# Will this change to a Trainium2 kernel pass its check?

The kernel runs 3 model parts in a row (tinystar, lstm, stablelm) on the 8 cores of one Trainium2 chip. It is written with Tile and Bass and kept as a source tree under src/, which a build step joins into one file. The check builds it, runs it in the instruction-level simulator with the race detector on, and compares the outputs with a reference. The source before the change passes.

## The change

~~~diff
--- a/src/duet.py
+++ b/src/duet.py
@@ -59,8 +59,8 @@
             (self.drive(1, high), self.own_inputs, self.columns, self.pump(3), self.drive(2, low), self.turn(2), self.decode.prepare),
             (self.product(0), self.drive(2, (2,)), self.first_rows, self.pump(2), self.drive(2, (3,)), self.turned_rows(0), self.turn(4)),
             (self.statistics, self.pump(3), self.drive(3, (0, 1, 2)), self.turn(2)),
-            (self.own_columns, self.pump(2), self.qkv(0), self.drive(3, (3,))),
-            (self.pump(2), self.qkv(1), self.product(1), self.rotate),
+            (self.own_columns, self.pump(3), self.qkv(0), self.drive(3, (3,))),
+            (self.pump(3), self.qkv(1), self.product(1), self.rotate),
             (self.queries, self.scores(0), self.pump(3), self.turned_rows(1), self.scores(1), self.rows(0, 1), self.weigh(0), self.weigh(1)),
             (self.pump(6), self.scores(2), self.scores(3), self.rows(2, 3), self.spread(0), self.spread(1), self.weigh(2), self.weigh(3),
              self.qkv(2), self.mixed(0), self.mixed(1), self.spread(2), self.spread(3), self.product(2)),
--- a/src/schedule.py
+++ b/src/schedule.py
@@ -32,7 +32,7 @@
     for slot, loads in ((0, w_q), (1, w_k), (6, (c0, *w_v))):
         for load in loads:
             load.over(slots[slot])
-    return [*first, *second[:3], w_back, w_in, h0a, h0b, b_in, w_own, *second[3:], c0, b_row, *keys[:12], *w_q, *w_k, *keys[12:],
+    return [*first, *second[:3], w_back, w_in, h0a, h0b, b_in, w_own, *second[3:], c0, b_row, *keys[:12], *w_q, *keys[12:], *w_k,
             *values[:8], *w_v, *values[8:], *w_o]
 def run(tc, ins, outs):
     nc = tc.nc
--- a/src/tinystar/layers.py
+++ b/src/tinystar/layers.py
@@ -3,16 +3,16 @@
 def run(lanes, arena, c, p, stream, exchange, ins, vectors, rows, y, tail, keys):
     gap = start.run(lanes, arena, c, p, stream, ins, vectors, (*p.rows, *rows))
     for l in range(LAYERS):
-        project.run(lanes, arena, c, p, l, stream, (1, 0)[l])
+        project.run(lanes, arena, c, p, l)
         exchange.gather(p.kvall[l][:], p.kv[:])
         if l == 0:
-            start.later(lanes, arena, c, p, ins, gap, vectors)
-        attend.run(lanes, arena, c, p, l, stream, (13, 14)[l])
+            start.later(lanes, arena, c, p, gap)
+        attend.run(lanes, arena, c, p, l, stream, (14, 16)[l])
         if l == 0:
             start.second_vectors(lanes, arena, c, p)
             lanes.nc.gpsimd.memset(p.qt[E:E + 1, :, :], 0.0)
         if l == 0:
-            ffn.run(lanes, arena, c, p, l, stream, exchange, (1, 2, 1))
+            ffn.run(lanes, arena, c, p, l, stream, exchange, (1, 1, 0))
         else:
-            ffn.run(lanes, arena, c, p, l, stream, exchange, (2, 2, 0), y, tail, lambda s: keys.turn(s, 14))
+            ffn.run(lanes, arena, c, p, l, stream, exchange, (2, 0, 0), y, tail, lambda s: keys.turn(s, 14))
 
--- a/src/tinystar/load.py
+++ b/src/tinystar/load.py
@@ -48,7 +48,7 @@
     up = view("tinystar_w_up")
     down = ins["tinystar_w_down"][l, :, :].rearrange("(b p k) n -> b p k n", p=P, k=KT)
     w_o = ins["tinystar_w_o"][l, :, :].rearrange("(u k e) n -> u e k n", u=2, e=E)
-    loads = [p.slots.load(view("tinystar_w_q"), LONG), p.slots.halves(w_o[0], w_o[1], LONG if l else RUN)]
+    loads = [p.slots.load(view("tinystar_w_q"), LONG), p.slots.halves(w_o[0], w_o[1], LONG)]
     run = RUN if l else LONG
     return loads + [p.slots.load(up[:, :, b * D:(b + 1) * D], run) for b in range(BLOCKS)] + [p.slots.load(down[b], run) for b in range(BLOCKS)]
 def loads(ins, p, l):
--- a/src/tinystar/project.py
+++ b/src/tinystar/project.py
@@ -29,7 +29,7 @@
     s.done(s.dve, arena.pairs[0])
     s.done(s.pe, p.wkv[l], arena.pairs[0])
 def queries(s, arena, p, l, w, tiles):
-    nc, counts = s.lanes.nc, []
+    nc = s.lanes.nc
     for n in range(HEADS // 2):
         out = arena.bank(2 + n)[:, 0:P]
         s.claim(s.pe, 2 + n)
@@ -45,12 +45,10 @@
                 lane.mark(nc.scalar.activation(dst, src, Act.Identity, bias=bias, scale=SCALE))
             s.give(2 + n, lane)
             s.done(lane, arena.pairs[1 + n // 2])
-        counts.append(ready)
     s.done(s.pe, p.ht, *arena.pairs[1:])
     s.done(s.dve, p.qt, p.vec[l])
     s.done(s.act, p.qt, p.vec[l])
-    return counts
-def run(lanes, arena, c, p, l, stream, loads):
+def run(lanes, arena, c, p, l):
     norm.power(lanes, c, p)
     with Section(lanes, f"project{l}") as s:
         tiles = normed(s, arena, c, p, l, G_A, B_A)
@@ -58,12 +56,10 @@
         keys_values(s, arena, p, l, tiles)
         s.done(s.pe, p.xn, c.ident)
         w = p.slots.take()
-        counts = queries(s, arena, p, l, w, tiles)
+        queries(s, arena, p, l, w, tiles)
         warm(s, arena, 1, c.ident[:], w[:, 0, 0:512], 7)
         p.slots.free(s, w)
         c.table(s, Act.Exp)
-        s.sp.wait(s.pe, counts[2])
-        stream.pump(s, loads)
         s.done(s.dve, p.ht, p.rstd)
         s.done(s.act, p.ht)
 
--- a/src/tinystar/start.py
+++ b/src/tinystar/start.py
@@ -48,13 +48,13 @@
         load.first_columns(s, arena, c, p, 0, 4, vectors)
         s.done(s.pe, arena.pairs[2], c.ident)
         s.done(s.dve, arena.pairs[2])
-    return gap
-def later(lanes, arena, c, p, ins, gap, vectors):
-    with Section(lanes, "masks") as s:
-        masks(s, arena, c, p, gap)
         load.other_vectors(s, ins, p, 0, vectors)
         load.first_vectors(s, ins, p, 1, vectors)
         load.other_vectors(s, ins, p, 1, vectors)
+    return gap
+def later(lanes, arena, c, p, gap):
+    with Section(lanes, "masks") as s:
+        masks(s, arena, c, p, gap)
         s.done(s.pe, p.mask, c.ident)
 def second_vectors(lanes, arena, c, p):
     with Section(lanes, "vectors") as s:
~~~

## Review

The diff moves other_vectors for both layers and first_vectors for layer 1 from later, inside the masks section, to the end of the start section in src/tinystar/start.py. This read asks what surrounds that hunk: which engine issues these loads, and what the start section has already claimed or finished.

~~~text
$ cat -n src/tinystar/start.py | sed -n '1,70p'
1	from src.common import moves, norm
2	from src.common.order import Section
3	from src.common.types import F32, P, Alu
4	from src.common.warm import warm
5	from src.tinystar import load
6	from src.tinystar.config import E, EPS, NEG, PARTS, ROWS
7	def gaps(nc, gap):
8	    for g in range(P // ROWS):
9	        nc.gpsimd.iota(gap[ROWS * g:ROWS * (g + 1), :], [[-128, 2], [-1, 8], [-8, 16]], base=0, channel_multiplier=8,
10	                       allow_small_or_imprecise_dtypes=True)
11	def rows_beyond(s, p):
12	    nc = s.lanes.nc
13	    s.dve.mark(nc.vector.memset(p.qt[E:P, :, :], 0.0))
14	    s.dve.mark(nc.vector.memset(p.kt[E:P, :, :], 1.0))
15	    s.dve.mark(nc.vector.memset(p.vt[:, :, E:], 1.0))
16	    s.done(s.dve, p.qt, p.kt, p.vt)
17	def masks(s, arena, c, p, gap):
18	    nc = s.lanes.nc
19	    s.dve.mark(nc.vector.tensor_scalar(gap[:], gap[:], c.core[:, 0:1], 0.0, Alu.add, Alu.is_ge))
20	    s.dve.wait_self()
21	    n = s.dve.mark(nc.vector.tensor_scalar(p.mask[:], gap[:], 1.0, -NEG, Alu.subtract, Alu.mult))
22	    s.pe.wait(s.dve, n)
23	    ps = arena.bank16(6)[:, 0:2 * P]
24	    n = moves.turn(s, c, ps, [p.mask[:, j * P:(j + 1) * P] for j in range(2)])
25	    moves.copy_after(s, s.act, p.maskt[:].rearrange("p j n -> p (j n)"), ps, (s.pe, n))
26	    s.done(s.dve, gap, p.mask, c.core)
27	    s.done(s.act, p.maskt, arena.pairs[3])
28	    s.done(s.pe, arena.pairs[3])
29	def run(lanes, arena, c, p, stream, ins, vectors, rows):
30	    nc = lanes.nc
31	    gap = arena.region("act", skip=36 * 1024).take("gap", [P, 2 * P], F32)
32	    gaps(nc, gap)
33	    for t in rows:
34	        nc.gpsimd.memset(t[:], 0.0)
35	    with Section(lanes, "start") as s:
36	        load.first_vectors(s, ins, p, 0, vectors, nc.scalar)
37	        stream.pump(s, 2)
38	        c.load_core(s)
39	        rows_beyond(s, p)
40	        s.pe.wait(s.dve, s.dve.n - 2)
41	        warm(s, arena, 0, c.ident[E:P, :], p.qt[E:P, 0, :], 8)
42	        s.done(s.pe, p.qt)
43	        norm.stats(s, [p.tokens[:, part] for part in PARTS], p, EPS)
44	        for part, x in zip(PARTS, p.x):
45	            moves.copy(s, s.act, x[:], p.tokens[:, part])
46	        s.done(s.act, p.tokens, *p.x)
47	        s.done(s.dve, p.tokens)
48	        load.first_columns(s, arena, c, p, 0, 4, vectors)
49	        s.done(s.pe, arena.pairs[2], c.ident)
50	        s.done(s.dve, arena.pairs[2])
51	    return gap
52	def later(lanes, arena, c, p, ins, gap, vectors):
53	    with Section(lanes, "masks") as s:
54	        masks(s, arena, c, p, gap)
55	        load.other_vectors(s, ins, p, 0, vectors)
56	        load.first_vectors(s, ins, p, 1, vectors)
57	        load.other_vectors(s, ins, p, 1, vectors)
58	        s.done(s.pe, p.mask, c.ident)
59	def second_vectors(lanes, arena, c, p):
60	    with Section(lanes, "vectors") as s:
61	        load.other_columns(s, p, 0)
62	        load.other_columns(s, p, 1)
63	        load.first_columns(s, arena, c, p, 1, 5, Arrived())
64	        s.done(s.pe, arena.pairs[2], c.ident)
65	        s.done(s.dve, arena.pairs[2])
66	class Arrived:
67	    n = 0
~~~

Lines 35-50 show first_vectors for layer 0 passing nc.scalar and first_columns being given the same vectors object; the issuing engine of other_vectors is not shown there. Following those calls from the hunk, this read of src/tinystar/load.py asks which tiles they write, which semaphore they increment, and which count first_columns waits for.

~~~text
$ cat -n src/tinystar/load.py | sed -n '1,75p'
1	import concourse.bass as bass
2	from src.common.stream import LONG, RUN, Load
3	from src.common.types import P, Alu
4	from src.tinystar.config import B_A, B_KV, B_M, B_Q, B_UP, BLOCKS, D, E, G_A, G_M, HEADS, KT, SCALE
5	def first(s, ins, c, p, lane):
6	    view = ins["tinystar_x"].rearrange("(i c) d -> i c d", c=8)[:, bass.ds(c.pid, 1), :]
7	    return s.load(lane, p.tokens[:], view.rearrange("i c d -> i (c d)"), p.tokens)
8	def key_value_weights(ins, p, l):
9	    view = lambda name: ins[name][l, :, :].rearrange("(p k) n -> p k n", k=KT)
10	    return Load(p.wkv[l], (p.wkv[l][:, :, 0:E], view("tinystar_w_k")), (p.wkv[l][:, :, E:P], view("tinystar_w_v")))
11	def first_vectors(s, ins, p, l, lane, engine=None):
12	    load = lambda out, in_: s.load(lane, out, in_, engine=engine)
13	    for at, name in ((G_A, "g_a"), (B_A, "b_a")):
14	        load(p.vec16[l][:, at:at + KT], ins["tinystar_" + name][l, :].rearrange("(p k) -> p k", k=KT))
15	    heads = ins["tinystar_b_q"][l, :].rearrange("(h e) -> h e", e=E)
16	    for h, name in enumerate(("b_k", "b_v")):
17	        cols = slice(h * E, (h + 1) * E)
18	        load(p.vrows[l][0:HEADS, cols], heads)
19	        load(p.vrows[l][HEADS:HEADS + 1, cols], ins["tinystar_" + name][l:l + 1, :])
20	    s.done(lane, p.vrows[l], p.vec16[l])
21	def other_vectors(s, ins, p, l, lane):
22	    load = lambda out, in_: s.load(lane, out, in_)
23	    for at, name in ((G_M, "g_m"), (B_M, "b_m")):
24	        load(p.other16[l][:, at - G_M:at - G_M + KT], ins["tinystar_" + name][l, :].rearrange("(p k) -> p k", k=KT))
25	    up = ins["tinystar_b_up"][l, :].rearrange("(b p k) -> p b k", p=P, k=KT)
26	    load(p.other16[l][:, B_UP - G_M:].rearrange("p (b k) -> p b k", k=KT), up)
27	    for h, name in enumerate(("b_o", "b_down")):
28	        load(p.rows[l][0:1, h * D:(h + 1) * D], ins["tinystar_" + name][l:l + 1, :])
29	    s.done(lane, p.rows[l], p.other16[l])
30	def first_columns(s, arena, c, p, l, bank, lane):
31	    nc = s.lanes.nc
32	    n = HEADS + 1
33	    ps = arena.bank16(bank)[:, 0:n]
34	    s.pe.wait(lane, lane.n)
35	    k = s.pe.mark(nc.tensor.transpose(ps, p.vrows[l][:], c.ident[0:n, 0:n]))
36	    s.done(s.pe, p.vrows[l])
37	    s.dve.wait(lane, lane.n)
38	    s.dve.mark(nc.vector.tensor_copy(p.vec[l][:, 0:G_M], p.vec16[l][:]))
39	    s.dve.wait(s.pe, k)
40	    s.dve.mark(nc.vector.tensor_scalar(p.vec[l][:, B_Q:B_KV], ps[:, 0:HEADS], SCALE, None, Alu.mult))
41	    s.dve.mark(nc.vector.tensor_copy(p.vec[l][:, B_KV:B_KV + 1], ps[:, HEADS:n]))
42	    s.done(s.dve, p.vec[l], p.vec16[l])
43	def other_columns(s, p, l):
44	    s.dve.mark(s.lanes.nc.vector.tensor_copy(p.vec[l][:, G_M:B_Q], p.other16[l][:]))
45	    s.done(s.dve, p.vec[l], p.other16[l])
46	def blocks(ins, p, l):
47	    view = lambda name: ins[name][l, :, :].rearrange("(p k) n -> p k n", k=KT)
48	    up = view("tinystar_w_up")
49	    down = ins["tinystar_w_down"][l, :, :].rearrange("(b p k) n -> b p k n", p=P, k=KT)
50	    w_o = ins["tinystar_w_o"][l, :, :].rearrange("(u k e) n -> u e k n", u=2, e=E)
51	    loads = [p.slots.load(view("tinystar_w_q"), LONG), p.slots.halves(w_o[0], w_o[1], LONG if l else RUN)]
52	    run = RUN if l else LONG
53	    return loads + [p.slots.load(up[:, :, b * D:(b + 1) * D], run) for b in range(BLOCKS)] + [p.slots.load(down[b], run) for b in range(BLOCKS)]
54	def loads(ins, p, l):
55	    return [key_value_weights(ins, p, l), *blocks(ins, p, l)]
~~~

Loads of first_vectors and other_vectors go to s.load on one lane, then s.done publishes vrows, vec16, rows and other16; other_columns at lines 43-45 has no wait of its own, and line 63 of start.py passes a lane with n equal 0. How do Section, imported from src/common/order.py, its load, done and wait order these?

~~~text
$ cat -n src/common/order.py | sed -n '1,80p'
1	class Lane:
2	    def __init__(self, engine, sem):
3	        self.engine, self.sem, self.n, self.seen = engine, sem, 0, {}
4	    def mark(self, inst, by=1):
5	        inst.then_inc(self.sem, by)
6	        self.n += by
7	        return self.n
8	    def wait(self, other, n):
9	        if n > self.seen.get(other, 0):
10	            self.engine.wait_ge(other.sem, n)
11	            self.seen[other] = n
12	    def wait_self(self):
13	        self.wait(self, self.n)
14	class Lanes:
15	    def __init__(self, tc, dmas):
16	        nc = tc.nc
17	        self.tc, self.nc = tc, nc
18	        self.spare = [tc.alloc_semaphore(f"dma{i}") for i in range(dmas)]
19	        self.pe = Lane(nc.tensor, tc.alloc_semaphore("lane_pe"))
20	        self.act = Lane(nc.scalar, tc.alloc_semaphore("lane_act"))
21	        self.dve = Lane(nc.vector, tc.alloc_semaphore("lane_dve"))
22	        self.pool = Lane(nc.gpsimd, tc.alloc_semaphore("lane_pool"))
23	        self.sp = Lane(nc.sync, None)
24	        self.dmas = []
25	    def dma(self):
26	        lane = Lane(None, self.spare.pop(0))
27	        self.dmas.append(lane)
28	        return lane
29	class Section:
30	    def __init__(self, lanes, name):
31	        self.lanes, self.name, self.keys, self.credits, self.arrivals = lanes, name, {}, {}, {}
32	        self.ends, self.hands, self.banks = {}, [], {}
33	        self.pe, self.act, self.dve, self.pool, self.sp = lanes.pe, lanes.act, lanes.dve, lanes.pool, lanes.sp
34	    def _all(self):
35	        return [self.pe, self.act, self.dve, self.pool, self.sp, *self.lanes.dmas]
36	    def __enter__(self):
37	        for lane in self._all():
38	            lane.n, lane.seen = 0, {}
39	        self.guard = self.lanes.tc.tile_critical(name=self.name, done=self.keys)
40	        self.guard.__enter__()
41	        return self
42	    def done(self, lane, *tensors):
43	        self.banks.update({(lane, t.name): (lane.n, t) for t in tensors if t.name.startswith("banks")})
44	        self.ends.setdefault(lane, {}).update((t.name, t) for t in tensors if not t.name.startswith("banks"))
45	    def hand(self, lane, *tensors, skip=0):
46	        self.hands.append((lane, lane.n + skip, tensors))
47	    def alone(self, c, lane, *tensors):
48	        self.hand(lane, *tensors)
49	        lane.mark(lane.engine.copy(c.spark[:], c.minus_half[:]) if lane is self.act else lane.engine.engine_nop())
50	    def early(self, lane, *tensors):
51	        lane.engine.clobber_nop([lane.engine.lower_ap(t[:]) for t in tensors])
52	    def give(self, what, lane, n=None):
53	        self.credits.setdefault(what, []).append((lane, lane.n if n is None else n))
54	    def claim(self, lane, *what):
55	        for one in what:
56	            for other, n in self.credits.pop(one, ()):
57	                lane.wait(other, n)
58	    def arrived(self, lane, tensor):
59	        for dma, n in self.arrivals.get(tensor.name, ()):
60	            lane.wait(dma, n)
61	    def load(self, lane, out, in_, *tensors, engine=None, run=None):
62	        cap = {"max_dma_last_dim": run} if run else {}
63	        n = lane.mark((engine or self.lanes.nc.sync).dma_start(out=out, in_=in_, **cap), 16)
64	        if tensors:
65	            self.done(lane, *tensors)
66	        return n
67	    def __exit__(self, *args):
68	        if args[0] is None:
69	            for (lane, _), (n, bank) in self.banks.items():
70	                self.keys.setdefault((lane.sem, n), []).append(bank[:])
71	            for lane, n, tensors in self.hands:
72	                self.keys.setdefault((lane.sem, min(n, lane.n)), []).extend(t[:] for t in tensors)
73	            for lane in self._all():
74	                if lane.n:
75	                    self.keys.setdefault((lane.sem, lane.n), []).extend(t[:] for t in self.ends.get(lane, {}).values())
76	        return self.guard.__exit__(*args)
~~~

order.py lines 4-13, 37-38 and 61-76 show one count per lane and section, waits on that semaphore's value, and done published at exit. Hazard A: vectors loads on sync reach the wait at load.py lines 34 and 37. Hazard B: placement of other16, rows and vrows. Hazard C: stream order and pump totals; hazard D: slots. Where are vectors and the loaded tiles made and used in src?

~~~text
$ grep -rnE 'vectors|other16|vrows|\.spare|lanes\.dma\(|Lanes\(' src
src/duet.py:8:    def __init__(self, lanes, arena, c, ls, sl, keys, stream, exchange, ins, vectors):
src/duet.py:11:        self.own, self.vectors, self.ins = lanes.dma(), vectors, ins
src/duet.py:80:            load.small(s, self.ins, sl, self.vectors)
src/tinystar/layers.py:3:def run(lanes, arena, c, p, stream, exchange, ins, vectors, rows, y, tail, keys):
src/tinystar/layers.py:4:    gap = start.run(lanes, arena, c, p, stream, ins, vectors, (*p.rows, *rows))
src/tinystar/layers.py:9:            start.later(lanes, arena, c, p, ins, gap, vectors)
src/tinystar/layers.py:12:            start.second_vectors(lanes, arena, c, p)
src/tinystar/start.py:29:def run(lanes, arena, c, p, stream, ins, vectors, rows):
src/tinystar/start.py:36:        load.first_vectors(s, ins, p, 0, vectors, nc.scalar)
src/tinystar/start.py:48:        load.first_columns(s, arena, c, p, 0, 4, vectors)
src/tinystar/start.py:52:def later(lanes, arena, c, p, ins, gap, vectors):
src/tinystar/start.py:55:        load.other_vectors(s, ins, p, 0, vectors)
src/tinystar/start.py:56:        load.first_vectors(s, ins, p, 1, vectors)
src/tinystar/start.py:57:        load.other_vectors(s, ins, p, 1, vectors)
src/tinystar/start.py:59:def second_vectors(lanes, arena, c, p):
src/tinystar/start.py:60:    with Section(lanes, "vectors") as s:
src/tinystar/plan.py:41:        self.vrows = [const.take(f"ts_vrows{l}", [VECTORS - B_Q, P], BF16) for l in range(LAYERS)]
src/tinystar/plan.py:43:        self.other16 = [const.take(f"ts_other16{l}", [P, B_Q - G_M], BF16) for l in range(LAYERS)]
src/tinystar/load.py:11:def first_vectors(s, ins, p, l, lane, engine=None):
src/tinystar/load.py:18:        load(p.vrows[l][0:HEADS, cols], heads)
src/tinystar/load.py:19:        load(p.vrows[l][HEADS:HEADS + 1, cols], ins["tinystar_" + name][l:l + 1, :])
src/tinystar/load.py:20:    s.done(lane, p.vrows[l], p.vec16[l])
src/tinystar/load.py:21:def other_vectors(s, ins, p, l, lane):
src/tinystar/load.py:24:        load(p.other16[l][:, at - G_M:at - G_M + KT], ins["tinystar_" + name][l, :].rearrange("(p k) -> p k", k=KT))
src/tinystar/load.py:26:    load(p.other16[l][:, B_UP - G_M:].rearrange("p (b k) -> p b k", k=KT), up)
src/tinystar/load.py:29:    s.done(lane, p.rows[l], p.other16[l])
src/tinystar/load.py:35:    k = s.pe.mark(nc.tensor.transpose(ps, p.vrows[l][:], c.ident[0:n, 0:n]))
src/tinystar/load.py:36:    s.done(s.pe, p.vrows[l])
src/tinystar/load.py:44:    s.dve.mark(s.lanes.nc.vector.tensor_copy(p.vec[l][:, G_M:B_Q], p.other16[l][:]))
src/tinystar/load.py:45:    s.done(s.dve, p.vec[l], p.other16[l])
src/schedule.py:39:    arena, lanes = Arena(nc), Lanes(tc, DMAS)
src/schedule.py:43:        tinystar_load.first(s, ins, c, ts, lanes.dma())
src/schedule.py:47:    keys, vectors = Keys(sl), lanes.dma()
src/schedule.py:51:        tinystar.run(lanes, arena, c, ts, stream, exchange, ins, vectors, (ls.b_in, sl.bias), ls.y0, hand_over, keys)
src/schedule.py:52:        Duet(lanes, arena, c, ls, sl, keys, stream, exchange, ins, vectors).run(outputs)
src/common/stream.py:32:        self.rings = [lanes.dma() for i in range(RING)]
src/common/order.py:18:        self.spare = [tc.alloc_semaphore(f"dma{i}") for i in range(dmas)]
src/common/order.py:26:        lane = Lane(None, self.spare.pop(0))
src/common/consts.py:16:        self.loaded = lanes.dma()
~~~

Each of the vectors calls shares the one lane that schedule.py line 47 makes, and plan.py lines 41 and 43 take vrows and other16 from const. Hazard A stands: start would have sixteen more loads on that semaphore around the waits of first_columns. Where does the library judge a wait that other increments can meet?

~~~text
$ grep -rnE '[Ss]emaphore race|sem(aphore)?_race|SemaphoreRace|ambiguous|race_detect|unordered (inc|sem)' lib/concourse
(library or docs, not printed)
~~~

That search pointed to lib/concourse/race_detector.pyi, with SemaphoreRace at line 42, but did not show its rule. For hazard A, what do the docs say of a semaphore wait that increments from several queues can reach?

~~~text
$ grep -rnE '(semaphore|increment).*(race|order|ambig|differen)|SemaphoreRace|race detector' docs
(library or docs, not printed)
~~~

The search pointed to docs 05-dma-engines.md line 147 (one DMA uses at most 16 engines, which finish independently, and each engine taking part adds one) and 02-tile.md lines 135 and 157 (sections: listed counts, entry waits); the race rule itself was not shown. For hazards C and D, from stream imported in load.py, what do pump, rings and slot loads wait for?

~~~text
$ cat -n src/common/stream.py | sed -n '1,80p'
1	RING = 10
2	RUN, LONG = 512, 1536
3	def split(out, in_, n):
4	    return [(out[:, i:i + n], in_[:, i:i + n]) for i in range(0, out.shape[1], n)]
5	class Load:
6	    def __init__(self, tensor, *copies, run=None):
7	        self.tensor, self.copies, self.names, self.run = tensor, copies, [tensor.name], run
8	    def over(self, *tensors):
9	        self.names += [t.name for t in tensors]
10	        return self
11	class Slots:
12	    def __init__(self, tensors):
13	        self.tensors, self.put, self.got = tensors, 0, 0
14	    def free(self, s, *tensors):
15	        s.hand(s.pe, *tensors)
16	        for t in tensors:
17	            s.give(t.name, s.pe)
18	    def load(self, view, run=RUN):
19	        self.put += 1
20	        t = self.tensors[(self.put - 1) % len(self.tensors)]
21	        return Load(t, *split(t[:], view, 1 if run == RUN else 2), run=run)
22	    def halves(self, low, high, run=RUN):
23	        load, n = self.load(low), 1 if run == RUN else 2
24	        half = load.tensor.shape[0] // 2
25	        return Load(load.tensor, *split(load.tensor[0:half], low, n), *split(load.tensor[half:], high, n), run=run)
26	    def take(self):
27	        self.got += 1
28	        return self.tensors[(self.got - 1) % len(self.tensors)]
29	class Stream:
30	    def __init__(self, lanes):
31	        self.lanes = lanes
32	        self.rings = [lanes.dma() for i in range(RING)]
33	        self.loads, self.sent = [], 0
34	    def add(self, loads):
35	        self.loads += loads
36	    def pump(self, s, n=1):
37	        for load in self.loads[self.sent:self.sent + n]:
38	            lane = self.rings[self.sent % RING]
39	            s.sp.wait(lane, lane.n)
40	            s.claim(s.sp, *load.names)
41	            for out, in_ in load.copies:
42	                s.load(lane, out, in_, run=load.run)
43	            s.hand(lane, load.tensor)
44	            s.arrivals.setdefault(load.tensor.name, []).append((lane, lane.n))
45	            self.sent += 1
~~~

For hazards B and C, from the hunk of src/schedule.py and its lines printed above: in what order are the loads queued, and what does over place them on?

~~~text
$ cat -n src/schedule.py | sed -n '1,60p'
1	from src.common.arena import Arena
2	from src.common.consts import Consts
3	from src.common.exchange import Exchange
4	from src.common.order import Lanes
5	from src.common.stream import RING, Stream, split
6	from src.duet import Duet
7	from src.outputs import Outputs
8	from src.lstm import load as lstm_load
9	from src.lstm import start as lstm_start
10	from src.lstm.config import STEPS
11	from src.lstm.plan import Plan as LstmPlan
12	from src.stablelm import load as stablelm_load
13	from src.stablelm.keys import Keys
14	from src.stablelm.plan import Plan as StablelmPlan
15	from src.tinystar import layers as tinystar
16	from src.tinystar import load as tinystar_load
17	from src.tinystar.plan import Plan as TinystarPlan
18	SENDS = 2 + 2 * 2 + 2 + STEPS + 1 + 1 + STEPS // 2 + 2 + 2
19	DMAS = RING + 4
20	def all_loads(ins, c, ts, ls, sl):
21	    first, second = tinystar_load.loads(ins, ts, 0), tinystar_load.loads(ins, ts, 1)
22	    keys = stablelm_load.cache(sl.raw, ins["stablelm_k_past"], lambda out, src: split(out, src, 4))
23	    values = stablelm_load.cache(sl.values, ins["stablelm_v_past"], lambda out, src: split(out, src, 4))
24	    w_q, w_k, w_v, w_o = stablelm_load.weights(ins, sl)
25	    slots = ts.slots.tensors
26	    for i, load in enumerate(values[12:]):
27	        load.over(sl.keys[i])
28	    for i, slot in ((0, 5), (2, 2), (4, 3), (6, 4)):
29	        for load in values[i:i + 2]:
30	            load.over(slots[slot])
31	    w_back, w_in, h0a, h0b, c0, b_row, b_in, w_own = lstm_load.loads(ins, c, ls)
32	    for slot, loads in ((0, w_q), (1, w_k), (6, (c0, *w_v))):
33	        for load in loads:
34	            load.over(slots[slot])
35	    return [*first, *second[:3], w_back, w_in, h0a, h0b, b_in, w_own, *second[3:], c0, b_row, *keys[:12], *w_q, *w_k, *keys[12:],
36	            *values[:8], *w_v, *values[8:], *w_o]
37	def run(tc, ins, outs):
38	    nc = tc.nc
39	    arena, lanes = Arena(nc), Lanes(tc, DMAS)
40	    ts, ls, sl = TinystarPlan(arena), LstmPlan(arena), StablelmPlan(arena)
41	    stream = Stream(lanes)
42	    def first(s, c):
43	        tinystar_load.first(s, ins, c, ts, lanes.dma())
44	    c = Consts(lanes, arena, first)
45	    outputs = Outputs(nc, outs, c.pid)
46	    stream.add(all_loads(ins, c, ts, ls, sl))
47	    keys, vectors = Keys(sl), lanes.dma()
48	    buffers = [*(t[:] for t in (*ts.kvall, *ts.htx, ts.partx, *ls.xt, *ls.state, sl.x, *sl.mixall, *sl.y2all)), *outputs.buffers()]
49	    with Exchange(tc, SENDS, buffers) as exchange:
50	        hand_over = lambda s, ready: lstm_start.turned(s, arena, c, ls, ready)
51	        tinystar.run(lanes, arena, c, ts, stream, exchange, ins, vectors, (ls.b_in, sl.bias), ls.y0, hand_over, keys)
52	        Duet(lanes, arena, c, ls, sl, keys, stream, exchange, ins, vectors).run(outputs)
~~~

stream.py lines 36-45 wait for a ring's own count and for credits already given, and schedule.py lines 35-36 fix the list; placement B lies in plan.py and is still open. For hazards C and D, where the pump in project goes, the counts in attend rise and those in ffn fall, in which order do attend, ffn and project pump, take, free, give and wait for arrival?

~~~text
$ grep -rnE 'pump|slots\.(take|free)|arrived|\.claim\(|\.give\(|Section\(|sp\.wait|^def run|loads' src/tinystar
src/tinystar/layers.py:3:def run(lanes, arena, c, p, stream, exchange, ins, vectors, rows, y, tail, keys):
src/tinystar/start.py:29:def run(lanes, arena, c, p, stream, ins, vectors, rows):
src/tinystar/start.py:35:    with Section(lanes, "start") as s:
src/tinystar/start.py:37:        stream.pump(s, 2)
src/tinystar/start.py:53:    with Section(lanes, "masks") as s:
src/tinystar/start.py:60:    with Section(lanes, "vectors") as s:
src/tinystar/project.py:35:        s.claim(s.pe, 2 + n)
src/tinystar/project.py:46:            s.give(2 + n, lane)
src/tinystar/project.py:53:def run(lanes, arena, c, p, l, stream, loads):
src/tinystar/project.py:55:    with Section(lanes, f"project{l}") as s:
src/tinystar/project.py:60:        w = p.slots.take()
src/tinystar/project.py:63:        p.slots.free(s, w)
src/tinystar/project.py:65:        s.sp.wait(s.pe, counts[2])
src/tinystar/project.py:66:        stream.pump(s, loads)
src/tinystar/ffn.py:12:        s.arrived(s.pe, weights[k // 6])
src/tinystar/ffn.py:51:            p.slots.free(s, weights[g - 1])
src/tinystar/ffn.py:63:def run(lanes, arena, c, p, l, stream, exchange, loads, y=None, tail=None, beside=None):
src/tinystar/ffn.py:65:    with Section(lanes, f"out{l}") as s:
src/tinystar/ffn.py:67:        w_o = p.slots.take()
src/tinystar/ffn.py:70:        p.slots.free(s, w_o)
src/tinystar/ffn.py:71:        stream.pump(s, loads[0])
src/tinystar/ffn.py:74:    ups, downs = ([p.slots.take() for _ in range(BLOCKS)] for _ in range(2))
src/tinystar/ffn.py:75:    with Section(lanes, f"norm{l}") as s:
src/tinystar/ffn.py:84:    with Section(lanes, f"up{l}") as s:
src/tinystar/ffn.py:96:        stream.pump(s, loads[1])
src/tinystar/ffn.py:98:    with Section(lanes, f"down{l}") as s:
src/tinystar/ffn.py:108:        p.slots.free(s, *downs)
src/tinystar/ffn.py:109:        stream.pump(s, loads[2])
src/tinystar/attend.py:37:        self.claim(bank, *([bank + 1] if m > 1 else []))
src/tinystar/attend.py:58:        self.claim(3)
src/tinystar/attend.py:70:        self.claim(bank)
src/tinystar/attend.py:91:            self.claim(bank)
src/tinystar/attend.py:112:        self.claim(3)
src/tinystar/attend.py:128:def run(lanes, arena, c, p, l, stream, loads):
src/tinystar/attend.py:129:    with Section(lanes, f"attend{l}") as s:
src/tinystar/attend.py:132:        s.sp.wait(s.pe, a.scored[0, 3])
src/tinystar/attend.py:133:        stream.pump(s, loads)
src/tinystar/load.py:51:    loads = [p.slots.load(view("tinystar_w_q"), LONG), p.slots.halves(w_o[0], w_o[1], LONG if l else RUN)]
src/tinystar/load.py:53:    return loads + [p.slots.load(up[:, :, b * D:(b + 1) * D], run) for b in range(BLOCKS)] + [p.slots.load(down[b], run) for b in range(BLOCKS)]
src/tinystar/load.py:54:def loads(ins, p, l):
~~~

For the totals of C, with the counts in the hunk of layers.py: old pumps give 2, 1, 13, 1, 2, 1, 0, 14, 2, 2, 0, a sum of 38; the new ones 2, 0, 14, 1, 1, 0, 0, 16, 2, 0, 0, a sum of 36. Following the hunk of src/duet.py, which pumps precede qkv(0) and qkv(1), now that w_k is queued after keys[12:]?

~~~text
$ cat -n src/duet.py | sed -n '8,86p'
8	    def __init__(self, lanes, arena, c, ls, sl, keys, stream, exchange, ins, vectors):
9	        self.lanes, self.arena, self.c, self.ls, self.sl, self.stream, self.exchange = lanes, arena, c, ls, sl, stream, exchange
10	        self.keys, self.decode = keys, attend.Decode(lanes.nc, arena, c, sl)
11	        self.own, self.vectors, self.ins = lanes.dma(), vectors, ins
12	    def turn(self, n):
13	        return lambda s: self.keys.turn(s, n)
14	    def pump(self, n):
15	        return lambda s: self.stream.pump(s, n)
16	    def drive(self, i, quarters, step=(0, 1)):
17	        return lambda s: cell.drive(s, self.arena, self.c, self.ls, i, quarters, step)
18	    def second_drive(self, s):
19	        self.drive(0, range(4), (1,))(s)
20	    def columns(self, s):
21	        load.columns(s, self.arena, self.c, self.sl, 4)
22	    def warm(self, n):
23	        def piece(s):
24	            warm(s, self.arena, 5, self.c.ident[:], self.ls.w_back[:, 0, :], n)
25	            s.done(s.pe, self.c.ident)
26	        return piece
27	    def own_inputs(self, s):
28	        project.own_columns(s, self.c, self.ls, s.dve)
29	    def product(self, i):
30	        return lambda s: project.product(s, self.arena, self.c, self.ls, i, 7)
31	    def turned_rows(self, i):
32	        return lambda s: project.turned(s, self.arena, self.c, self.ls, i, 7)
33	    def first_rows(self, s):
34	        project.first_rows(s, self.arena, self.c, self.ls, 6)
35	    def statistics(self, s):
36	        heads.statistics(s, self.sl)
37	    def own_columns(self, s):
38	        load.own_input(s, self.c, self.sl, self.own)
39	    def qkv(self, part):
40	        return lambda s: heads.project(s, self.arena, self.c, self.sl, part)
41	    def rotate(self, s):
42	        heads.rotate(s, self.sl)
43	    def queries(self, s):
44	        heads.spread(s, self.arena, self.c, self.sl, self.decode)
45	    def scores(self, g):
46	        return lambda s: self.decode.scores(s, g)
47	    def rows(self, *groups):
48	        return lambda s: self.decode.rows(s, *groups)
49	    def weigh(self, g):
50	        return lambda s: self.decode.weigh(s, g)
51	    def spread(self, g):
52	        return lambda s: self.decode.spread(s, g)
53	    def mixed(self, g):
54	        return lambda s: self.decode.mix(s, g)
55	    def pieces(self):
56	        low, high = (0, 1), (2, 3)
57	        return (
58	            (self.second_drive, self.pump(3), self.drive(1, low), self.turn(4)),
59	            (self.drive(1, high), self.own_inputs, self.columns, self.pump(3), self.drive(2, low), self.turn(2), self.decode.prepare),
60	            (self.product(0), self.drive(2, (2,)), self.first_rows, self.pump(2), self.drive(2, (3,)), self.turned_rows(0), self.turn(4)),
61	            (self.statistics, self.pump(3), self.drive(3, (0, 1, 2)), self.turn(2)),
62	            (self.own_columns, self.pump(2), self.qkv(0), self.drive(3, (3,))),
63	            (self.pump(2), self.qkv(1), self.product(1), self.rotate),
64	            (self.queries, self.scores(0), self.pump(3), self.turned_rows(1), self.scores(1), self.rows(0, 1), self.weigh(0), self.weigh(1)),
65	            (self.pump(6), self.scores(2), self.scores(3), self.rows(2, 3), self.spread(0), self.spread(1), self.weigh(2), self.weigh(3),
66	             self.qkv(2), self.mixed(0), self.mixed(1), self.spread(2), self.spread(3), self.product(2)),
67	        )
68	    def sends(self):
69	        ls, sl, gather = self.ls, self.sl, self.exchange.gather
70	        rows = lambda i: lambda: self.outputs.rows(self.exchange, ls, i)
71	        tokens, store = lambda: self.outputs.tokens(self.exchange, ls), self.outputs
72	        return ((), (), (lambda: gather(sl.x[:], ls.first[:]),), (), (rows(0),), (), (rows(1), lambda: store.store_rows(0)), (tokens,))
73	    def run(self, outputs):
74	        self.outputs = outputs
75	        lanes, arena, c, ls, sl = self.lanes, self.arena, self.c, self.ls, self.sl
76	        start.send_inputs(ls, self.exchange)
77	        with Section(lanes, "start_state") as s:
78	            start.start_state(s, arena, c, ls)
79	            c.table(s, Act.Exp)
80	            load.small(s, self.ins, sl, self.vectors)
81	            self.keys.turn(s, 6)
82	        for n, (pieces, sends) in enumerate(zip(self.pieces(), self.sends())):
83	            steps.run(lanes, arena, c, ls, n, self.exchange, pieces, sends)
84	            if n == 3:
85	                norm.power(lanes, c, sl, self.exchange.cc.last_trigger)
86	                with Section(lanes, "centre") as s:
~~~

duet.py lines 58-63 give pumps 3, 3, 2, 3, then 2 and 2 before (3 and 3 after): 51 and 53 sent by then before the change, 50 and 53 after. Whether w_q and w_k lie within those counts was not shown. How many loads do weights, cache and lstm loads make, and what is BLOCKS?

~~~text
$ grep -rnE 'BLOCKS.*=|^HEADS|^D, |^LAYERS|KT.* = |def (cache|weights|loads)|Load\(|for [a-z]+ in range.*\]$|slots = ' src
src/outputs.py:8:        self.y1 = [nc.dram_tensor(f"y1all{i}", [SEQS, 8, 2 * P], BF16) for i in range(STEPS // 2)]
src/tinystar/config.py:1:LAYERS = 2
src/tinystar/config.py:3:KT = D // 128
src/tinystar/config.py:5:BLOCKS = UT // KT
src/tinystar/plan.py:27:        self.pt = [act.take(f"ts_pt{i}", [P, 512], BF16) for i in range(4)]
src/tinystar/plan.py:40:        self.rows = [const.take(f"ts_rows{l}", [P, 2 * D], BF16) for l in range(LAYERS)]
src/tinystar/plan.py:41:        self.vrows = [const.take(f"ts_vrows{l}", [VECTORS - B_Q, P], BF16) for l in range(LAYERS)]
src/tinystar/plan.py:42:        self.vec16 = [const.take(f"ts_vec16{l}", [P, G_M], BF16) for l in range(LAYERS)]
src/tinystar/plan.py:43:        self.other16 = [const.take(f"ts_other16{l}", [P, B_Q - G_M], BF16) for l in range(LAYERS)]
src/tinystar/plan.py:44:        self.vec = [const.take(f"ts_vec{l}", [P, VECTORS], F32) for l in range(LAYERS)]
src/tinystar/plan.py:46:        self.slots = Slots([ring.take(f"ts_w{i}", [P, 6, D], BF16) for i in range(7)])
src/tinystar/attend.py:117:        heads = [upper(4 * g + h) for h in range(PER)]
src/tinystar/load.py:10:    return Load(p.wkv[l], (p.wkv[l][:, :, 0:E], view("tinystar_w_k")), (p.wkv[l][:, :, E:P], view("tinystar_w_v")))
src/tinystar/load.py:53:    return loads + [p.slots.load(up[:, :, b * D:(b + 1) * D], run) for b in range(BLOCKS)] + [p.slots.load(down[b], run) for b in range(BLOCKS)]
src/tinystar/load.py:54:def loads(ins, p, l):
src/schedule.py:25:    slots = ts.slots.tensors
src/common/arena.py:28:        self.pairs = [nc.alloc_psum_tensor(f"banks{2 * i}{2 * i + 1}", [P, 1024], F32) for i in range(4)]
src/common/stream.py:4:    return [(out[:, i:i + n], in_[:, i:i + n]) for i in range(0, out.shape[1], n)]
src/common/stream.py:21:        return Load(t, *split(t[:], view, 1 if run == RUN else 2), run=run)
src/common/stream.py:25:        return Load(load.tensor, *split(load.tensor[0:half], low, n), *split(load.tensor[half:], high, n), run=run)
src/common/stream.py:32:        self.rings = [lanes.dma() for i in range(RING)]
src/common/order.py:18:        self.spare = [tc.alloc_semaphore(f"dma{i}") for i in range(dmas)]
src/common/exchange.py:31:        peers = [get_cc_xor_peer_info(r, r) for r in range(CORES)]
src/lstm/config.py:2:KT = HID // 128
src/lstm/plan.py:11:        self.state = [act.take(f"ls_state{i}", [P, 2, KT, SEQS], BF16) for i in range(4)]
src/lstm/plan.py:16:        self.send = [act.take(f"ls_send{i}", [P, SEQS], BF16) for i in range(2)]
src/lstm/plan.py:17:        self.cell = [act.take(f"ls_cell{i}", [P, SEQS], F32) for i in range(2)]
src/lstm/plan.py:22:        self.y1 = [act.take(f"ls_y1{i}", [SEQS, 2, P], BF16) for i in range(4)]
src/lstm/plan.py:32:        self.h0 = [keys.take(f"ls_h0{i}", [SEQS, HID // 2], BF16) for i in range(2)]
src/lstm/load.py:7:    return Load(w, *((w[:, :, q * P:(q + 1) * P], view[:, q, bass.ds(pid, 1), :, :].rearrange("p c k u -> p (c k) u")) for q in range(4)))
src/lstm/load.py:10:def loads(ins, c, p):
src/lstm/load.py:12:    b_in = Load(p.b_in, *((p.b_in[0:1, q * P:(q + 1) * P], bias[:, q, bass.ds(c.pid, 1), :].rearrange("o c u -> o (c u)")) for q in range(4)))
src/lstm/load.py:16:    h0 = [Load(t, (t[:], ins["lstm_h0"][:, i * HID // 2:(i + 1) * HID // 2])) for i, t in enumerate(p.h0)]
src/lstm/load.py:17:    return [gate_columns(c.pid, p.w_back, ins["lstm_w_back"]), gate_columns(c.pid, p.w_in, ins["lstm_w_in"]), *h0, Load(p.c0, (p.c0[:], c0)),
src/lstm/load.py:18:            Load(p.b_row, (p.b_row[:], b_row)), b_in, Load(p.w_own, (p.w_own[:], w_own))]
src/stablelm/config.py:3:KT = D // 128
src/stablelm/plan.py:19:        self.keys = [keys.take(f"sl_k{i}", [P, CHUNK, P, 2], BF16) for i in range(BATCH // CHUNK)]
src/stablelm/plan.py:21:        self.raw = [keys.take(f"sl_raw{i}", [P, CHUNK, RUN], BF16) for i in range(BATCH // CHUNK)]
src/stablelm/plan.py:39:        self.y2all = [late.take(f"sl_y2all{i}", [P, 8, OWN], BF16) for i in range(2)]
src/stablelm/plan.py:45:        self.px = [dead.take(f"sl_px{g}", [P, 2, 8, PER], BF16) for g in range(GROUPS)]
(48 lines in all)
~~~

BLOCKS is printed as UT // KT, without its value; plan.py line 46 shows seven slots, and lines 40-43 give vrows, vec16, rows and other16 a take for each layer, and line 44 vec; the rest of const was not shown. Hazard A weighs most. The earlier search pointed to SemaphoreRace at line 42 of lib/concourse/race_detector.pyi: what does the detector hold against a wait that unordered increments can reach?

~~~text
$ cat -n lib/concourse/race_detector.pyi | sed -n '1,75p'
(library or docs, not printed)
~~~

The stub names SemaphoreRace as a RaceCondition but does not show its rule. The value of BLOCKS, the rest of const, and the order of the gpsimd memset of p.rows (start.py lines 33-34) before the moved load stay open. Does the run of the changed kernel stop on the vectors semaphore in section start?

## Verdict

1. The change moves other_vectors(0), first_vectors(1) and other_vectors(1) from section masks into start, after first_columns (start.py 48), on the same vectors lane.
2. Before: start held six loads on that lane (load.py 13-19), 6 x 16 = 96, issued on nc.scalar. PE and DVE wait for 96 (load.py 34, 37), which was the whole count. A new section counts from 0 (order.py 37-38).
3. Now: 5 + 6 + 5 = 16 more loads add 256 to the same semaphore in the same section. They go to nc.sync (order.py 63), another queue. Neither other_vectors nor first_vectors waits on sync for PE or DVE, and tracing them after first_columns does not order them after its waits.
4. Parts of these loads can therefore lift the semaphore to 96 while layer 0's vrows and vec16 are still arriving; the transpose and the copy would read stale bytes. The detector likely reports the wait as a semaphore race. This weighs most.
5. Pumps: 38 before the duet become 36; duet.py 62-63 add one each, so both total 53 after line 63. qkv(0) follows 50 loads, qkv(1) follows 53. Seven slots (plan.py 46) and the summed order likely leave w_k sent in time; the number of loads in each weight group was not printed, so this stays open, weighed low.
6. Open too: the memset of p.rows (start.py 33-34) against its load, and const placement; both weighed low.

Forecast: semaphore race.

## The check

~~~text
tile_stack_tinystar_lstm_stablelm.py: 35 modules, 1676 lines
E   concourse.bass_interp.WorkerRaceCondition: Worker process crashed during simulation: 1 (exit code 1), 2 (exit code 1), 3 (exit code 1), 4 (exit code 1), 5 (exit code 1), 6 (exit code 1), 7 (exit code 1), 8 (exit code 1)
E   Worker 1 raised bass_rust.SemaphoreRace: DVE (I-347) waits for semaphore $113 dma12 >= 96, which can be met by Activation (I-312) (incremented it to 16), Activation (I-313) (incremented it to 32), Activation (I-314) (incremented it to 48), Activation (I-315) (incremented it to 64), Activation (I-316) (incremented it to 80), Activation (I-317) (incremented it to 96) and also by Activation (I-317) (incremented it to 96), SP (I-351) (incremented it to 112), SP (I-352) (incremented it to 128), SP (I-353) (incremented it to 144), SP (I-354) (incremented it to 160), SP (I-355) (incremented it to 176): on hardware the wait may pass after either.
E   (The other workers' errors are in this exception's `raised`, and on stderr.)
1 failed
~~~

## Finding the cause

The run stopped: DVE (I-347) waits for dma12 at least 96, which six Activation loads meet, and which SP loads I-351 to I-355 can also help meet. That is the wait of load.py line 37. Do the messages of the other workers in check.log name the same wait alone, or further waits?

~~~text
$ grep -rnE 'raised bass_rust|SemaphoreRace|RaceCondition|uninitialized|conflicting' check.log
30:bass_rust.SemaphoreRace: DVE (I-347) waits for semaphore $113 dma12 >= 96, which can be met by Activation (I-312) (incremented it to 16), Activation (I-313) (incremented it to 32), Activation (I-314) (incremented it to 48), Activation (I-315) (incremented it to 64), Activation (I-316) (incremented it to 80), Activat
44:bass_rust.SemaphoreRace: DVE (I-347) waits for semaphore $113 dma12 >= 96, which can be met by Activation (I-312) (incremented it to 16), Activation (I-313) (incremented it to 32), Activation (I-314) (incremented it to 48), Activation (I-315) (incremented it to 64), Activation (I-316) (incremented it to 80), Activat
58:bass_rust.SemaphoreRace: DVE (I-347) waits for semaphore $113 dma12 >= 96, which can be met by Activation (I-312) (incremented it to 16), Activation (I-313) (incremented it to 32), Activation (I-314) (incremented it to 48), Activation (I-315) (incremented it to 64), Activation (I-316) (incremented it to 80), Activat
72:bass_rust.SemaphoreRace: DVE (I-347) waits for semaphore $113 dma12 >= 96, which can be met by Activation (I-312) (incremented it to 16), Activation (I-313) (incremented it to 32), Activation (I-314) (incremented it to 48), Activation (I-315) (incremented it to 64), Activation (I-316) (incremented it to 80), Activat
86:bass_rust.SemaphoreRace: DVE (I-347) waits for semaphore $113 dma12 >= 96, which can be met by Activation (I-312) (incremented it to 16), Activation (I-313) (incremented it to 32), Activation (I-314) (incremented it to 48), Activation (I-315) (incremented it to 64), Activation (I-316) (incremented it to 80), Activat
100:bass_rust.SemaphoreRace: DVE (I-347) waits for semaphore $113 dma12 >= 96, which can be met by Activation (I-312) (incremented it to 16), Activation (I-313) (incremented it to 32), Activation (I-314) (incremented it to 48), Activation (I-315) (incremented it to 64), Activation (I-316) (incremented it to 80), Activa
114:bass_rust.SemaphoreRace: DVE (I-347) waits for semaphore $113 dma12 >= 96, which can be met by Activation (I-312) (incremented it to 16), Activation (I-313) (incremented it to 32), Activation (I-314) (incremented it to 48), Activation (I-315) (incremented it to 64), Activation (I-316) (incremented it to 80), Activa
128:bass_rust.SemaphoreRace: DVE (I-347) waits for semaphore $113 dma12 >= 96, which can be met by Activation (I-312) (incremented it to 16), Activation (I-313) (incremented it to 32), Activation (I-314) (incremented it to 48), Activation (I-315) (incremented it to 64), Activation (I-316) (incremented it to 80), Activa
142:E   concourse.bass_interp.WorkerRaceCondition: Worker process crashed during simulation: 1 (exit code 1), 2 (exit code 1), 3 (exit code 1), 4 (exit code 1), 5 (exit code 1), 6 (exit code 1), 7 (exit code 1), 8 (exit code 1)
[cut]
~~~

What does the changed src/tinystar/start.py hold from line 35 on, and does any load or pump on sync in section start come after first_columns besides the moved calls?

~~~text
$ cat -n src/tinystar/start.py | sed -n '29,67p'
29	def run(lanes, arena, c, p, stream, ins, vectors, rows):
30	    nc = lanes.nc
31	    gap = arena.region("act", skip=36 * 1024).take("gap", [P, 2 * P], F32)
32	    gaps(nc, gap)
33	    for t in rows:
34	        nc.gpsimd.memset(t[:], 0.0)
35	    with Section(lanes, "start") as s:
36	        load.first_vectors(s, ins, p, 0, vectors, nc.scalar)
37	        stream.pump(s, 2)
38	        c.load_core(s)
39	        rows_beyond(s, p)
40	        s.pe.wait(s.dve, s.dve.n - 2)
41	        warm(s, arena, 0, c.ident[E:P, :], p.qt[E:P, 0, :], 8)
42	        s.done(s.pe, p.qt)
43	        norm.stats(s, [p.tokens[:, part] for part in PARTS], p, EPS)
44	        for part, x in zip(PARTS, p.x):
45	            moves.copy(s, s.act, x[:], p.tokens[:, part])
46	        s.done(s.act, p.tokens, *p.x)
47	        s.done(s.dve, p.tokens)
48	        load.first_columns(s, arena, c, p, 0, 4, vectors)
49	        s.done(s.pe, arena.pairs[2], c.ident)
50	        s.done(s.dve, arena.pairs[2])
51	        load.other_vectors(s, ins, p, 0, vectors)
52	        load.first_vectors(s, ins, p, 1, vectors)
53	        load.other_vectors(s, ins, p, 1, vectors)
54	    return gap
55	def later(lanes, arena, c, p, gap):
56	    with Section(lanes, "masks") as s:
57	        masks(s, arena, c, p, gap)
58	        s.done(s.pe, p.mask, c.ident)
59	def second_vectors(lanes, arena, c, p):
60	    with Section(lanes, "vectors") as s:
61	        load.other_columns(s, p, 0)
62	        load.other_columns(s, p, 1)
63	        load.first_columns(s, arena, c, p, 1, 5, Arrived())
64	        s.done(s.pe, arena.pairs[2], c.ident)
65	        s.done(s.dve, arena.pairs[2])
66	class Arrived:
67	    n = 0
~~~

The earlier docs search pointed to 02-tile.md lines 135 and 157 on critical sections. For a wait placed on sync inside section start, and for the memset of p.rows ahead of it, what does Tile do at a section's entry and with the listed counts?

~~~text
$ cat -n docs/trainium-docs/programming-models/02-tile.md | sed -n '126,170p'
(library or docs, not printed)
~~~

The printed check.log lines 30 to 128 name the same DVE (I-347) wait eight times; what the PE wait would have raised was not shown. start.py lines 51-53 have the sixteen moved loads after line 48, with no later pump in start; 02-tile.md says that in a section with done= body instructions get Tile's waits for earlier work on the tensors they access, which covers the p.rows memset. Does a wait of sync on DVE cure the race?

The message names the DVE wait for dma12 at 96, the vectors wait of load.py line 37. Six loads of first_vectors on the Activation queue add 6 x 16 = 96. The change put other_vectors(0), first_vectors(1) and other_vectors(1) at start.py lines 51-53, in the same section and on the same lane. Those calls go to nc.sync with no wait on PE or DVE, so SP raises the same semaphore from another queue while the Activation loads may be incomplete; five SP loads are named in the message. The PE wait of line 34 is open in the same way. Before the change those loads lay in section masks, counted separately. A wait of sync for the last DVE mark of first_columns orders them: that mark follows the DVE wait and, through count k, the PE wait.

~~~diff
--- a/src/tinystar/start.py
+++ b/src/tinystar/start.py
@@ -48,6 +48,7 @@
         load.first_columns(s, arena, c, p, 0, 4, vectors)
         s.done(s.pe, arena.pairs[2], c.ident)
         s.done(s.dve, arena.pairs[2])
+        s.sp.wait(s.dve, s.dve.n)
         load.other_vectors(s, ins, p, 0, vectors)
         load.first_vectors(s, ins, p, 1, vectors)
         load.other_vectors(s, ins, p, 1, vectors)
~~~

The kernel likely passes. The SP loads start after both waits on dma12 have been met, so no SP increment can reach a wait for 96, and nothing in first_columns depends on SP work issued after the new wait. The remaining doubt is the reordered weight stream in the duet.

~~~text
tile_stack_tinystar_lstm_stablelm.py: 35 modules, 1677 lines
Relative error of output 0 in the simulator: 4.565e-03
Relative error of output 1 in the simulator: 4.891e-03
Relative error of output 2 in the simulator: 5.973e-03
1 passed
~~~

## Why

In section start, six loads of first_vectors for layer 0 go out on nc.scalar and raise the vectors semaphore, dma12, to 96, the count that PE and DVE await in first_columns (src/tinystar/load.py, lines 34 and 37). The change put sixteen more loads on it in that section, on nc.sync, unordered against those waits. The first run stopped with SemaphoreRace: DVE's wait could also be met with SP increments. The patch added one line, s.sp.wait(s.dve, s.dve.n), before the moved loads, and the check passed. The runs do not isolate PE's wait.

In these runs DVE's wait failed where SP loads raised its semaphore in the same section, unordered against it; it held with those loads in section masks, as before the change, or behind sync's wait for DVE's last mark in first_columns.

Read before the verdict: src/tinystar/start.py:1-70, src/tinystar/load.py:1-75, src/common/order.py:1-80, src/common/stream.py:1-80, src/schedule.py:1-60, src/duet.py:8-86, lib/concourse/race_detector.pyi:1-75.
